# Will this change to a Trainium2 kernel pass its check?

The kernel runs 3 model parts in a row (ditl, mixerb, mamba370) on the 8 cores of one Trainium2 chip. It is written with Tile and Bass and kept as a source tree under src/, which a build step joins into one file. The check builds it, runs it in the instruction-level simulator with the race detector on, and compares the outputs with a reference. The source before the change passes.

## The change

~~~diff
--- a/src/ditl/attention.py
+++ b/src/ditl/attention.py
@@ -1,7 +1,7 @@
 from src.common import exchange
 from src.common.kit import ACT, ALU, AX, bf16, f32
 T_AT, A_AT = (1, 2, 4, 6), (3, 5, 7, 8)
-M_AT, C_AT, X_AT = (1, 2, 3, 5), (4, 6, 9, 10), (8, 12)
+M_AT, C_AT, X_AT = (1, 2, 3, 4), (7, 8, 11, 12), (10, 14)
 T_BANK = (4, 7)
 def scores(k, c, half):
     t, p = k.t, k.pe
@@ -14,8 +14,8 @@
         p.matmul(f32(k, u), lhsT=t.qT[hs, q0:q0 + 128], rhs=t.kT[hs, :], start=True, stop=True).then_inc(k.PE, 1)
     c.pe += 4
     c.scores = c.pe - 3
-def weigh(k, c, half, behind):
-    t, p, v, p0, a0, d0 = k.t, k.pe, k.dve, c.pe, c.act, c.dve
+def weigh(k, c, half, between, behind):
+    t, p, v, a0, d0 = k.t, k.pe, k.dve, c.act, c.dve
     g = lambda n: getattr(t, n + str(half))
     mx, sm, rc, mix, pr, pT = *(g(n) for n in ("mx", "sm", "rc", "mix")), t.pr, t.pT
     def maximum(u):
@@ -57,17 +57,21 @@
         k.pool.wait_ge(k.DVE, d0 + X_AT[i])
         exchange.scatter_tile(k, c, g("mixR")[:, i, :], mix[:, i, :], f"mix{half}{'ab'[i]}")
     for u in range(4):
+        maximum(u)
         exponential(u)
-    c.act = a0 + 4
+    c.act, c.dve = a0 + 4, d0 + 4
+    between(k, c)
     behind(k, c)
-    maximum(0), maximum(1), maximum(2), copied(0), maximum(3), copied(1), normalized(0), copied(2), copied(3), normalized(1)
+    p0 = c.pe
+    copied(0), copied(1), normalized(0), copied(2), copied(3), normalized(1)
     transposed(0), transposed(1), result(0), transposed(2), result(1), transposed(3), result(2), result(3)
-    c.pe, c.dve = p0 + 8, d0 + 12
+    c.pe, c.dve = p0 + 8, d0 + 14
     c.bank[0:4] = [(k.ACT, a0 + 1 + u) for u in range(4)]
-    c.bank[4], c.bank[7], c.bank[6] = (k.DVE, d0 + C_AT[2]), (k.DVE, d0 + C_AT[3]), (k.DVE, d0 + 12)
+    c.bank[4], c.bank[7], c.bank[6] = (k.DVE, d0 + C_AT[2]), (k.DVE, d0 + C_AT[3]), (k.DVE, d0 + 14)
 def prepare(k, c, half):
     t, p, v, a0, d0 = k.t, k.pe, k.dve, c.act, c.dve
     mx, sm = getattr(t, f"mx{half}"), getattr(t, f"sm{half}")
+    k.pe.wait_ge(k.ACT, c.qT0)
     scores(k, c, half)
     for u in range(4):
         v.wait_ge(k.PE, c.scores + u)
--- a/src/ditl/config.py
+++ b/src/ditl/config.py
@@ -4,8 +4,8 @@
 COND, BMA = 0, 8
 BQ, BK, BUP, BO, BDN, BMB = 0, 1, 2, 6, 14, 22
 GATE1, SHIFT2, SCALE2, GATE2 = 0, 8, 16, 24
-L_COND, L_X, L_WMA, L_WK, L_WQ, L_VB, L_PICK, L_WV, L_WMB, L_WO, L_WUP, L_WDN = 0, (1, 2, 3, 4), 5, 6, 7, 8, 9, 10, 11, 12, 13, 14
-ON_ACT = 3
+L_COND, L_X, L_WMA, L_WK, L_WQ, L_VB, L_WV, L_WMB, L_PICK, L_WO, L_WUP, L_WDN = 0, (1, 2, 3, 4), 5, 6, 7, 8, 9, 10, 11, 12, 13, 14
+ON_ACT = 5
 END = 15
 def rows(src, n=None):
     return src.rearrange("(n p) -> n p", p=128)
@@ -26,9 +26,9 @@
         [(t.wk[:], chunks(g("w_k")))],
         [(t.wq[:], chunks(g("w_q")))],
         vec + [(t.bv[:], rows(g("b_v")))],
-        [(t.pick[:, 16:32], t.id[:, bass.ds(pid * 16, 16)])],
         [(t.wv[:], chunks(g("w_v")))],
         [(t.wmB[:], wm[:, :, bass.ds(pid * 512 + 2048, 512)]), (t.vrowB2[:], rows(g("b_mod")[bass.ds(pid * 512 + 2048, 512)]))],
+        [(t.pick[:, 16:32], t.id[:, bass.ds(pid * 16, 16)])],
         [(t.wo[:], chunks(g("w_o")))],
         [(t.wup[:], chunks(g("w_up")))],
         [(t.wdn[:], chunks(g("w_down")))],
--- a/src/ditl/plan.py
+++ b/src/ditl/plan.py
@@ -10,7 +10,7 @@
     ("sg", [128, 8], F32), ("sc", [128, 8], BF16), ("mineA", [128, 2], F32), ("mA", [128, 8, 2], F32), ("mineB", [128, 4], F32), ("mB", [128, 8, 4], F32),
     ("g1", [128, 8], F32), ("st", [128, 4, 2, 6], F32), ("mv", [128, 4, 2], F32), ("ve", [128, 4], F32), ("rs", [128, 4], F32),
     ("mcols", [128, 6, 8], F32), ("mhl", [128, 2, 6, 8], BF16), ("mrows", [128, 6, 256], F32), ("pick", [128, 48], BF16),
-    ("qT", [128, 512], BF16), ("kT", [128, 512], BF16), ("val", [128, 4, 128], BF16),
+    ("bq8", [128, 1], F32), ("qT", [128, 512], BF16), ("kT", [128, 512], BF16), ("val", [128, 4, 128], BF16),
     ("pr", [128, 4, 512], BF16), ("pT", [128, 2, 2, 4, 128], BF16),
 ]
 def of_half(h):
--- a/src/ditl/qkv.py
+++ b/src/ditl/qkv.py
@@ -7,8 +7,10 @@
     k.dve.wait_ge(k.PE, at)
     k.dve.wait_ge(k.DVE, c.vcolB)
     k.dve.tensor_scalar(t.qT[:, half * 256:half * 256 + 256], f32(k, Q, 256), t.vcolB[:, cfg.BQ:cfg.BQ + 1], 0.125, ALU.add, ALU.mult).then_inc(k.DVE, 1)
-    c.dve = c.qT = c.dve + 1
-    c.bank[Q] = (k.DVE, c.dve)
+    k.dve.tensor_scalar(t.bq8[:], t.vcolB[:, cfg.BQ:cfg.BQ + 1], 0.125, None, ALU.mult).then_inc(k.DVE, 1)
+    c.qT, c.bq8 = c.dve + 1, c.dve + 2
+    c.dve += 2
+    c.bank[Q] = (k.DVE, c.qT)
 def keys_and_queries(k, c):
     t, p, p0, a0 = k.t, k.pe, c.pe, c.act
     p.wait_ge(*c.bank[K])
@@ -53,5 +55,9 @@
         mm = p.matmul(f32(k, Q, 256), lhsT=t.wq[:, kk, :], rhs=t.hT[:, kk, 0:256], start=kk == 0, stop=kk == 7)
     mm.then_inc(k.PE, 1)
     c.pe += 1
-    query_bias(k, c, 0, c.pe)
+    k.act.wait_ge(k.PE, c.pe)
+    k.act.wait_ge(k.DVE, c.bq8)
+    k.act.activation(t.qT[:, 0:256], f32(k, Q, 256), ACT.Identity, bias=t.bq8[:], scale=0.125).then_inc(k.ACT, 1)
+    c.act = c.qT0 = c.act + 1
+    c.bank[Q] = (k.ACT, c.act)
 
--- a/src/mixerb/token_mix.py
+++ b/src/mixerb/token_mix.py
@@ -24,18 +24,20 @@
         p.wait_ge(k.ACT, a0 + 1 + j)
         for i in range(2):
             for c0, n in PARTS:
-                mm = p.matmul(acc(i, c0, n), lhsT=wtd[:, j, i * 128:i * 128 + 128], rhs=t.tg[:, j, c0:c0 + n], start=False, stop=j == 2)
+                if j == 0:
+                    p.wait_ge(*c.bank[4 + 2 * i + (c0 > 0)])
+                mm = p.matmul(acc(i, c0, n), lhsT=wtd[:, j, i * 128:i * 128 + 128], rhs=t.tg[:, j, c0:c0 + n], start=j == 0, stop=j == 2)
             if j == 2 or i == 1:
                 mm.then_inc(k.PE, 1)
+    def residual():
+        p.wait_ge(x_arrival, exchange.ARRIVED)
+        for i in range(2):
+            for c0, n in PARTS:
+                q = c0 // 256
+                p.matmul(acc(i, c0, n), lhsT=t.id[:], rhs=tile(x, i)[:, q:q + n // 256, :], start=False, stop=False)
     wait(k, p, cfg.l_tok(b))
-    p.wait_ge(x_arrival, exchange.ARRIVED)
-    for i in range(2):
-        for c0, n in PARTS:
-            q = c0 // 256
-            p.wait_ge(*c.bank[4 + 2 * i + (c0 > 0)])
-            p.matmul(acc(i, c0, n), lhsT=t.id[:], rhs=tile(x, i)[:, q:q + n // 256, :], start=True, stop=False)
     p.wait_ge(getattr(k.X, f"th{b}"), exchange.ARRIVED)
-    up(0), up(1), up(2), down(0), down(1), down(2)
+    up(0), up(1), up(2), down(0), down(1), residual(), down(2)
     k.act.wait_ge(k.DVE, c.vcolM)
     for j in range(3):
         k.act.wait_ge(k.PE, p0 + UP_AT[j])
--- a/src/schedule.py
+++ b/src/schedule.py
@@ -25,16 +25,15 @@
     static = dcfg.loads(k, 0)
     k.at = stream.table([len(b) for b in static + mcfg.loads(k) + bcfg.loads(k, 0)])
     stream.issue(k, k.act, static, 0, dcfg.ON_ACT)
-    stream.issue(k, k.sp, static, dcfg.ON_ACT, dcfg.L_WMA)
     pid = k.sp.partition_id()
     bundles = dcfg.loads(k, pid) + mcfg.loads(k) + bcfg.loads(k, pid)
     def load(first, last, behind):
         k.sp.wait_ge(getattr(k.L, behind), LEFT)
         stream.issue(k, k.sp, bundles, first, last)
-    stream.issue(k, k.sp, bundles, dcfg.L_WMA, dcfg.L_PICK)
+    stream.issue(k, k.sp, bundles, dcfg.L_WMA, dcfg.L_WV)
     ditl_front(k, c)
     k.sp.wait_ge(k.DVE, c.ident)
-    load(dcfg.L_PICK, dcfg.L_WUP, "modA")
+    load(dcfg.L_WV, dcfg.L_WUP, "modA")
     load(dcfg.L_WUP, dcfg.END, "mix1b")
     ditl_back(k, c)
     k.sp.wait_ge(k.PE, c.mod_read)
@@ -81,26 +80,29 @@
     warm.spin(k, c, 2, 7)
     norm1.modulate(k, c)
     qkv.keys_and_queries(k, c)
-    mod.product(k, c, t.wmB, 4, dcfg.L_WMB, 7)
+    attention.scores(k, c, 1)
+    qkv.values(k, c)
+    mod.product(k, c, t.wmB, 4, dcfg.L_WMB, 4)
     c.mod_read = c.pe
+    attention.weigh(k, c, 1, second_modulation, qkv.copy_values)
+def second_modulation(k, c):
+    t = k.t
     mod.columns(k, c, dcfg.L_WMB, t.vrowB2[:], t.vcolB[:, 22:26], 5)
     k.dve.wait_ge(k.DVE, c.dve)
-    mod.send(k, c, t.mineB, t.mB, t.vcolB[:, dcfg.BMB:dcfg.BMB + 4], 7, c.mod_read, "modB")
-    attention.scores(k, c, 1)
-    qkv.values(k, c)
-    attention.weigh(k, c, 1, qkv.copy_values)
+    mod.send(k, c, t.mineB, t.mB, t.vcolB[:, dcfg.BMB:dcfg.BMB + 4], 4, c.mod_read, "modB")
 def ditl_back(k, c):
     bfold.constants(k, c)
+    warm.spin(k, c, 2, 5)
     oproj.own_rows(k, c, 1, 3)
     own = c.pe
+    mod.gathered(k, c)
     qkv.queries(k, c)
-    mod.gathered(k, c)
     mod.along_rows(k, c, mod.GATE1, 2)
     rows1 = (k.ACT, c.act)
     oproj.prepare(k, c, 1, 3, own, rows1)
     mod.along_rows(k, c, mod.SCALE2, 5)
-    warm.spin(k, c, 3, 7)
     oproj.emit(k, c, 1, 5, 3)
+    warm.spin(k, c, 3, 1)
     norm2.statistics(k, c, 1, 2)
     norm2.emit(k, c, 1, 2, 5)
     attention.prepare(k, c, 0)
@@ -117,10 +119,11 @@
     mlp.down(k, c, 1, 0, hid, (0, 1))
     mlp.down(k, c, 1, 1, hid, (4, 5))
     mfold.columns(k, c, 6)
-    mfold.token_rows(k, c, 0, 2)
     oproj.emit(k, c, 0, 7, 6)
     finish.emit(k, c, 1, 1)
     finish.send(k, c, 1)
+    mfold.token_rows(k, c, 0, 2)
+    warm.spin(k, c, 3, 4)
 def mixer(k, c):
     t = k.t
     x, sums, full, arrival = t.y01[:96, :], t.yss1[:96, :], t.y0f1, k.X.y01
@@ -133,17 +136,18 @@
             finish.prepare(k, c, 0)
             mfold.bias(k, c, 0, 5)
             mfold.gain(k, c, 0)
-            warm.spin(k, c, 6, 0)
+            warm.spin(k, c, 8, 0)
         else:
             mlp.down(k, c, 0, 0, c.hid0, (2, 3))
             bfold.vectors(k, c, 3)
             mfold.bias(k, c, 1, 5)
             mfold.gain(k, c, 1)
-            warm.spin(k, c, 4, 0)
         token_mix.emit(k, c, b, full, arrival)
         if b == 1:
             bfold.diagonals(k, c)
+        warm.spin(k, c, 7, 2)
         channel_norm.emit(k, c, b)
+        warm.spin(k, c, 2, 2)
         channel_mlp.emit(k, c, b)
         if b == 0:
             mlp.up(k, c, 0, (4, 5))
~~~

## Review

The diff moves the load order, the attention counts, the query bias in queries onto the activation engine and the residual matmul of the token mix. Which files does src hold?

~~~text
$ wc -l src/*
    1 src/NAME
  206 src/build.py
   28 src/common/arena.py
   14 src/common/exchange.py
   21 src/common/kit.py
   30 src/common/ownernorm.py
   14 src/common/ownersum.py
   43 src/common/setup.py
   20 src/common/stream.py
    6 src/common/warm.py
  115 src/ditl/attention.py
   35 src/ditl/config.py
   22 src/ditl/finish.py
   42 src/ditl/mlp.py
   82 src/ditl/modulation.py
   55 src/ditl/norm1.py
   22 src/ditl/norm2.py
   49 src/ditl/oproj.py
   23 src/ditl/plan.py
   56 src/ditl/qkv.py
   32 src/main.py
   23 src/mamba370/config.py
   35 src/mamba370/conv.py
   87 src/mamba370/decay.py
   56 src/mamba370/fold.py
    9 src/mamba370/gate.py
   38 src/mamba370/link.py
   37 src/mamba370/mix.py
   55 src/mamba370/out.py
   17 src/mamba370/plan.py
   32 src/mamba370/rms.py
   71 src/mixerb/channel_mlp.py
   60 src/mixerb/channel_norm.py
   31 src/mixerb/config.py
   53 src/mixerb/fold.py
   14 src/mixerb/plan.py
   47 src/mixerb/token_mix.py
   10 src/mixerb/token_norm.py
  202 src/schedule.py
 1793 total
~~~

The listing showed 39 files in src, with src/schedule.py at 202 lines and src/ditl/attention.py at 115. In which order does the old schedule call the phases the change moves?

~~~text
$ cat -n src/schedule.py | sed -n '1,80p'
1	from src.common import setup, stream, warm
2	from src.common.arena import end_of
3	from src.common.exchange import ARRIVED, LEFT
4	from src.common.kit import ALU, start_counts
5	from src.ditl import attention, config as dcfg, finish, mlp, modulation as mod, norm1, norm2, oproj, plan as dplan, qkv
6	from src.mamba370 import config as bcfg, conv, decay, fold as bfold, gate, link, mix, out as bout, plan as bplan, rms
7	from src.mixerb import channel_mlp, channel_norm, config as mcfg, fold as mfold, plan as mplan, token_mix, token_norm
8	RA = (0, dplan.MODULATION)
9	RL = (0, bplan.LATE)
10	RT = (6144, mplan.ROWS)
11	R0 = (end_of(RA), setup.REGION + dplan.WEIGHTS + dplan.SMALL)
12	R1 = (end_of(R0), dplan.EARLY)
13	RM = (end_of(R0), mplan.ACTS)
14	R2 = (max(end_of(R1), end_of(RM)), dplan.of_half(1) + dplan.of_half(0))
15	R3 = (end_of(R2), dplan.RESULT + mplan.WEIGHTS + bplan.WEIGHTS)
16	RB = (R2[0], bplan.ACTS)
17	REGIONS = [RA, RL, RT, R0, R1, RM, R2, R3, RB]
18	ARRIVALS = ["modA", "modB", "mix1a", "mix1b", "mix0a", "mix0b", "h21", "h20", "rs1a", "rs1b", "rs0a", "rs0b", "y01", "y00",
19	            "th0", "th1", "c0a", "c0b", "c1a", "c1b", "xn0", "xn1", "xT", "ba", "bb", "y2"]
20	GATES = ["modA", "mix1b", "h21", "th0"]
21	def emit(k):
22	    c = start_counts(k)
23	    c.wcu = [0, 0]
24	    t = k.t
25	    static = dcfg.loads(k, 0)
26	    k.at = stream.table([len(b) for b in static + mcfg.loads(k) + bcfg.loads(k, 0)])
27	    stream.issue(k, k.act, static, 0, dcfg.ON_ACT)
28	    stream.issue(k, k.sp, static, dcfg.ON_ACT, dcfg.L_WMA)
29	    pid = k.sp.partition_id()
30	    bundles = dcfg.loads(k, pid) + mcfg.loads(k) + bcfg.loads(k, pid)
31	    def load(first, last, behind):
32	        k.sp.wait_ge(getattr(k.L, behind), LEFT)
33	        stream.issue(k, k.sp, bundles, first, last)
34	    stream.issue(k, k.sp, bundles, dcfg.L_WMA, dcfg.L_PICK)
35	    ditl_front(k, c)
36	    k.sp.wait_ge(k.DVE, c.ident)
37	    load(dcfg.L_PICK, dcfg.L_WUP, "modA")
38	    load(dcfg.L_WUP, dcfg.END, "mix1b")
39	    ditl_back(k, c)
40	    k.sp.wait_ge(k.PE, c.mod_read)
41	    load(mcfg.FIRST, mcfg.l_down(0), "h21")
42	    x = mixer(k, c)
43	    load(mcfg.l_down(0), len(bundles), "th0")
44	    mamba(k, c, x)
45	    e = k.pool
46	    for n in ("y01", "y00", "xn1", "y2"):
47	        e.wait_ge(getattr(k.X, n), ARRIVED)
48	    e.wait_ge(k.sent, c.sent)
49	    e.wait_ge(k.DVE, c.dve)
50	    e.wait_ge(k.ACT, c.act)
51	    e.wait_ge(k.PE, c.pe)
52	    e.nop().then_inc(k.end, 1)
53	    stored = {"y0f1": "y01", "y0f0": "y00", "y1f": "xn1", "y2f": "y2"}
54	    done = {(getattr(k.X, x), ARRIVED): [getattr(t, n)[:]] for n, x in stored.items()}
55	    done[(k.end, 1)] = [getattr(t, n)[:] for n in vars(t) if n not in stored] + [k.banks[:]]
56	    return done
57	def ditl_front(k, c):
58	    t = k.t
59	    setup.first(k, c)
60	    setup.rest(k, c)
61	    mod.silu_cond(k, c)
62	    norm1.stats_on_act(k, c, 0)
63	    norm1.stats(k, c, 1)
64	    g = c.pool
65	    norm1.stats(k, c, 2)
66	    mod.product(k, c, t.wmA, 2, dcfg.L_WMA, 4)
67	    at = c.pe
68	    mod.columns(k, c, dcfg.L_WMA, t.vrowA2[:], t.vcolA[:, 8:10], 5)
69	    k.dve.wait_ge(k.DVE, c.dve)
70	    mod.send(k, c, t.mineA, t.mA, t.vcolA[:, dcfg.BMA:dcfg.BMA + 2], 4, at, "modA")
71	    norm1.scale(k, c, 0, g - 1, ALU.add)
72	    warm.spin(k, c, 2, 7)
73	    norm1.scale(k, c, 1, g)
74	    warm.spin(k, c, 2, 7)
75	    norm1.stats(k, c, 3)
76	    norm1.scale(k, c, 2, g + 1)
77	    warm.spin(k, c, 3, 7)
78	    norm1.scale(k, c, 3, g + 2)
79	    mod.columns(k, c, dcfg.L_VB, t.vrowB[:], t.vcolB[:, 0:22], 5)
80	    c.vcolB = c.dve
~~~

Which calls follow in lines 80 to 159, around ditl_back and the mixer?

~~~text
$ cat -n src/schedule.py | sed -n '80,159p'
80	    c.vcolB = c.dve
81	    warm.spin(k, c, 2, 7)
82	    norm1.modulate(k, c)
83	    qkv.keys_and_queries(k, c)
84	    mod.product(k, c, t.wmB, 4, dcfg.L_WMB, 7)
85	    c.mod_read = c.pe
86	    mod.columns(k, c, dcfg.L_WMB, t.vrowB2[:], t.vcolB[:, 22:26], 5)
87	    k.dve.wait_ge(k.DVE, c.dve)
88	    mod.send(k, c, t.mineB, t.mB, t.vcolB[:, dcfg.BMB:dcfg.BMB + 4], 7, c.mod_read, "modB")
89	    attention.scores(k, c, 1)
90	    qkv.values(k, c)
91	    attention.weigh(k, c, 1, qkv.copy_values)
92	def ditl_back(k, c):
93	    bfold.constants(k, c)
94	    oproj.own_rows(k, c, 1, 3)
95	    own = c.pe
96	    qkv.queries(k, c)
97	    mod.gathered(k, c)
98	    mod.along_rows(k, c, mod.GATE1, 2)
99	    rows1 = (k.ACT, c.act)
100	    oproj.prepare(k, c, 1, 3, own, rows1)
101	    mod.along_rows(k, c, mod.SCALE2, 5)
102	    warm.spin(k, c, 3, 7)
103	    oproj.emit(k, c, 1, 5, 3)
104	    norm2.statistics(k, c, 1, 2)
105	    norm2.emit(k, c, 1, 2, 5)
106	    attention.prepare(k, c, 0)
107	    oproj.own_rows(k, c, 0, 5)
108	    oproj.prepare(k, c, 0, 5, c.pe, rows1)
109	    mod.along_rows(k, c, mod.GATE2, 6)
110	    c.rows2 = (k.ACT, c.act)
111	    finish.prepare(k, c, 1)
112	    attention.transposes(k, c)
113	    warm.spin(k, c, 2, 5)
114	    mlp.up(k, c, 1, (2, 3))
115	    hid = c.hid
116	    attention.results(k, c, 0)
117	    mlp.down(k, c, 1, 0, hid, (0, 1))
118	    mlp.down(k, c, 1, 1, hid, (4, 5))
119	    mfold.columns(k, c, 6)
120	    mfold.token_rows(k, c, 0, 2)
121	    oproj.emit(k, c, 0, 7, 6)
122	    finish.emit(k, c, 1, 1)
123	    finish.send(k, c, 1)
124	def mixer(k, c):
125	    t = k.t
126	    x, sums, full, arrival = t.y01[:96, :], t.yss1[:96, :], t.y0f1, k.X.y01
127	    for b in mcfg.BLOCKS:
128	        if b == 0:
129	            norm2.statistics(k, c, 0, 2)
130	        token_norm.emit(k, c, b, x, sums, 3)
131	        if b == 0:
132	            norm2.emit(k, c, 0, 2, 7)
133	            finish.prepare(k, c, 0)
134	            mfold.bias(k, c, 0, 5)
135	            mfold.gain(k, c, 0)
136	            warm.spin(k, c, 6, 0)
137	        else:
138	            mlp.down(k, c, 0, 0, c.hid0, (2, 3))
139	            bfold.vectors(k, c, 3)
140	            mfold.bias(k, c, 1, 5)
141	            mfold.gain(k, c, 1)
142	            warm.spin(k, c, 4, 0)
143	        token_mix.emit(k, c, b, full, arrival)
144	        if b == 1:
145	            bfold.diagonals(k, c)
146	        channel_norm.emit(k, c, b)
147	        channel_mlp.emit(k, c, b)
148	        if b == 0:
149	            mlp.up(k, c, 0, (4, 5))
150	            c.hid0 = c.hid
151	            mfold.token_rows(k, c, 1, 2)
152	        else:
153	            mlp.down(k, c, 0, 1, c.hid0, (4, 5))
154	        channel_mlp.owner(k, c, b, 3)
155	        x, sums = getattr(t, f"xn{b}")[:], getattr(t, f"xss{b}")[:]
156	        full, arrival = (t.xA, t.y1f)[b], getattr(k.X, f"xn{b}")
157	        if b == 0:
158	            channel_mlp.send(k, c, b, full)
159	    return x
~~~

Lines 57 to 159 show the call order, with the queries before mod.gathered in ditl_back. How does attention count on its engines, and which memory does each piece read?

~~~text
$ cat -n src/ditl/attention.py | sed -n '1,80p'
1	from src.common import exchange
2	from src.common.kit import ACT, ALU, AX, bf16, f32
3	T_AT, A_AT = (1, 2, 4, 6), (3, 5, 7, 8)
4	M_AT, C_AT, X_AT = (1, 2, 3, 5), (4, 6, 9, 10), (8, 12)
5	T_BANK = (4, 7)
6	def scores(k, c, half):
7	    t, p = k.t, k.pe
8	    p.wait_ge(k.ACT, c.kT)
9	    p.wait_ge(k.DVE, c.qT)
10	    for u in range(4):
11	        i, hs = u // 2, slice(u % 2 * 64, u % 2 * 64 + 64)
12	        q0 = half * 256 + i * 128
13	        p.wait_ge(*c.bank[u])
14	        p.matmul(f32(k, u), lhsT=t.qT[hs, q0:q0 + 128], rhs=t.kT[hs, :], start=True, stop=True).then_inc(k.PE, 1)
15	    c.pe += 4
16	    c.scores = c.pe - 3
17	def weigh(k, c, half, behind):
18	    t, p, v, p0, a0, d0 = k.t, k.pe, k.dve, c.pe, c.act, c.dve
19	    g = lambda n: getattr(t, n + str(half))
20	    mx, sm, rc, mix, pr, pT = *(g(n) for n in ("mx", "sm", "rc", "mix")), t.pr, t.pT
21	    def maximum(u):
22	        v.wait_ge(k.PE, c.scores + u)
23	        v.tensor_reduce(mx[:, u:u + 1], f32(k, u), AX.X, ALU.max, negate=True).then_inc(k.DVE, 1)
24	    def exponential(u):
25	        k.act.wait_ge(k.DVE, d0 + M_AT[u])
26	        k.act.activation(pr[:, u, :], f32(k, u), ACT.Exp, bias=mx[:, u:u + 1], accum_out=sm[:, u:u + 1]).then_inc(k.ACT, 1)
27	    def transposed(u):
28	        p.wait_ge(k.ACT, a0 + 1 + u)
29	        p.wait_ge(*(c.bank[T_BANK[u]] if u < 2 else (k.DVE, d0 + C_AT[u - 2])))
30	        for kt in range(4):
31	            mm = p.transpose(bf16(k, T_BANK[u % 2])[:, kt * 128:kt * 128 + 128], pr[:, u, kt * 128:kt * 128 + 128], t.id[:])
32	        mm.then_inc(k.PE, 1)
33	    def copied(u):
34	        v.wait_ge(k.PE, p0 + T_AT[u])
35	        if u >= 2:
36	            v.wait_ge(k.PE, p0 + A_AT[u - 2])
37	        v.tensor_copy(pT[:, 0, u % 2].rearrange("p t c -> p (t c)"), bf16(k, T_BANK[u % 2], 512)).then_inc(k.DVE, 1)
38	    def result(u):
39	        if u == 0:
40	            p.wait_ge(k.ACT, c.val)
41	            p.wait_ge(*c.bank[6])
42	        p.wait_ge(k.DVE, d0 + C_AT[u])
43	        if u == 2:
44	            p.wait_ge(k.DVE, d0 + X_AT[0])
45	        hs = slice(u % 2 * 64, u % 2 * 64 + 64)
46	        for kt in range(4):
47	            mm = p.matmul(f32(k, 6)[:, u * 64:u * 64 + 64], lhsT=pT[:, 0, u % 2, kt, :], rhs=t.val[:, kt, hs], start=kt == 0, stop=kt == 3)
48	        mm.then_inc(k.PE, 1)
49	    def normalized(i):
50	        s = slice(2 * i, 2 * i + 2)
51	        v.wait_ge(k.ACT, a0 + 2 * i + 2)
52	        v.reciprocal(rc[:, s], sm[:, s]).then_inc(k.DVE, 1)
53	        v.wait_ge(k.DVE, d0 + X_AT[i] - 1)
54	        v.wait_ge(k.PE, p0 + A_AT[2 * i + 1])
55	        v.tensor_tensor(mix[:, i, :].rearrange("p (h e) -> p h e", h=2), f32(k, 6)[:, i * 128:i * 128 + 128].rearrange("p (h e) -> p h e", h=2),
56	                        rc[:, s].unsqueeze(2).to_broadcast([128, 2, 64]), ALU.mult).then_inc(k.DVE, 1)
57	        k.pool.wait_ge(k.DVE, d0 + X_AT[i])
58	        exchange.scatter_tile(k, c, g("mixR")[:, i, :], mix[:, i, :], f"mix{half}{'ab'[i]}")
59	    for u in range(4):
60	        exponential(u)
61	    c.act = a0 + 4
62	    behind(k, c)
63	    maximum(0), maximum(1), maximum(2), copied(0), maximum(3), copied(1), normalized(0), copied(2), copied(3), normalized(1)
64	    transposed(0), transposed(1), result(0), transposed(2), result(1), transposed(3), result(2), result(3)
65	    c.pe, c.dve = p0 + 8, d0 + 12
66	    c.bank[0:4] = [(k.ACT, a0 + 1 + u) for u in range(4)]
67	    c.bank[4], c.bank[7], c.bank[6] = (k.DVE, d0 + C_AT[2]), (k.DVE, d0 + C_AT[3]), (k.DVE, d0 + 12)
68	def prepare(k, c, half):
69	    t, p, v, a0, d0 = k.t, k.pe, k.dve, c.act, c.dve
70	    mx, sm = getattr(t, f"mx{half}"), getattr(t, f"sm{half}")
71	    scores(k, c, half)
72	    for u in range(4):
73	        v.wait_ge(k.PE, c.scores + u)
74	        v.tensor_reduce(mx[:, u:u + 1], f32(k, u), AX.X, ALU.max, negate=True).then_inc(k.DVE, 1)
75	        k.act.wait_ge(k.DVE, d0 + 1 + u)
76	        k.act.activation(t.pr[:, u, :], f32(k, u), ACT.Exp, bias=mx[:, u:u + 1], accum_out=sm[:, u:u + 1]).then_inc(k.ACT, 1)
77	        c.bank[u] = (k.ACT, a0 + 1 + u)
78	    c.act, c.dve = a0 + 4, d0 + 4
79	    c.early = (a0 + 1, c.pe + 1)
80	def transposes(k, c):
~~~

Which banks, engines and counts does the query and key code use?

~~~text
$ cat -n src/ditl/qkv.py | sed -n '1,56p'
1	from src.common.kit import ACT, ALU, f32
2	from src.common.stream import wait
3	from src.ditl import config as cfg
4	K, V, Q = 4, 5, 6
5	def query_bias(k, c, half, at):
6	    t = k.t
7	    k.dve.wait_ge(k.PE, at)
8	    k.dve.wait_ge(k.DVE, c.vcolB)
9	    k.dve.tensor_scalar(t.qT[:, half * 256:half * 256 + 256], f32(k, Q, 256), t.vcolB[:, cfg.BQ:cfg.BQ + 1], 0.125, ALU.add, ALU.mult).then_inc(k.DVE, 1)
10	    c.dve = c.qT = c.dve + 1
11	    c.bank[Q] = (k.DVE, c.dve)
12	def keys_and_queries(k, c):
13	    t, p, p0, a0 = k.t, k.pe, c.pe, c.act
14	    p.wait_ge(*c.bank[K])
15	    p.wait_ge(*c.bank[Q])
16	    wait(k, p, cfg.L_WK)
17	    wait(k, p, cfg.L_WQ)
18	    for kk in range(8):
19	        p.wait_ge(k.DVE, c.hT + kk)
20	        mk = p.matmul(f32(k, K), lhsT=t.wk[:, kk, :], rhs=t.hT[:, kk, :], start=kk == 0, stop=kk == 7)
21	        mq = p.matmul(f32(k, Q, 256), lhsT=t.wq[:, kk, :], rhs=t.hT[:, kk, 256:512], start=kk == 0, stop=kk == 7)
22	    mk.then_inc(k.PE, 1)
23	    mq.then_inc(k.PE, 1)
24	    k.act.wait_ge(k.PE, p0 + 1)
25	    k.act.wait_ge(k.DVE, c.vcolB)
26	    k.act.activation(t.kT[:], f32(k, K), ACT.Identity, bias=t.vcolB[:, cfg.BK:cfg.BK + 1]).then_inc(k.ACT, 1)
27	    c.pe, c.act = p0 + 2, a0 + 1
28	    c.kT = a0 + 1
29	    c.bank[K] = (k.ACT, a0 + 1)
30	    query_bias(k, c, 1, p0 + 2)
31	def values(k, c):
32	    t, p = k.t, k.pe
33	    p.wait_ge(*c.bank[V])
34	    wait(k, p, cfg.L_WV)
35	    wait(k, p, cfg.L_VB)
36	    for tt in range(4):
37	        out = f32(k, V)[:, tt * 128:tt * 128 + 128]
38	        p.matmul(out, lhsT=t.ones[0:1, :], rhs=t.bv[:], start=tt == 0, stop=False)
39	        for kk in range(8):
40	            mm = p.matmul(out, lhsT=t.hT[:, kk, tt * 128:tt * 128 + 128], rhs=t.wv[:, kk, :], start=False, stop=kk == 7 and tt == 3)
41	    mm.then_inc(k.PE, 1)
42	    c.pe = c.values = c.pe + 1
43	def copy_values(k, c):
44	    t = k.t
45	    k.act.wait_ge(k.PE, c.values)
46	    k.act.copy(t.val[:].rearrange("p t c -> p (t c)"), f32(k, V)).then_inc(k.ACT, 1)
47	    c.act = c.val = c.act + 1
48	    c.bank[V] = (k.ACT, c.act)
49	def queries(k, c):
50	    t, p = k.t, k.pe
51	    p.wait_ge(*c.bank[Q])
52	    for kk in range(8):
53	        mm = p.matmul(f32(k, Q, 256), lhsT=t.wq[:, kk, :], rhs=t.hT[:, kk, 0:256], start=kk == 0, stop=kk == 7)
54	    mm.then_inc(k.PE, 1)
55	    c.pe += 1
56	    query_bias(k, c, 0, c.pe)
~~~

Which banks, counts and semaphores do mod.product, mod.columns, mod.send, mod.gathered and mod.along_rows use?

~~~text
$ cat -n src/ditl/modulation.py | sed -n '1,80p'
1	from src.common import exchange
2	from src.common.kit import ACT, ALU, bf16, f32
3	from src.common.stream import wait
4	from src.ditl import config as cfg
5	def silu_cond(k, c):
6	    t, p0, a0, d0 = k.t, c.pe, c.act, c.dve
7	    wait(k, k.pe, cfg.L_COND)
8	    k.pe.wait_ge(k.DVE, c.ident)
9	    k.pe.transpose(bf16(k, 5, 8), t.vrowA[:], t.id[:8, :8]).then_inc(k.PE, 1)
10	    k.dve.wait_ge(k.PE, p0 + 1)
11	    k.dve.tensor_copy(t.vcolA[:, 0:8], bf16(k, 5, 8)).then_inc(k.DVE, 1)
12	    cond = t.vcolA[:, cfg.COND:cfg.COND + 8]
13	    k.act.wait_ge(k.DVE, d0 + 1)
14	    k.act.activation(t.sg[:], cond, ACT.Tanh, scale=0.5).then_inc(k.ACT, 1)
15	    k.dve.wait_ge(k.ACT, a0 + 1)
16	    k.dve.tensor_scalar(t.sg[:], t.sg[:], 0.5, 0.5, ALU.mult, ALU.add).then_inc(k.DVE, 1)
17	    k.dve.wait_ge(k.DVE, d0 + 2)
18	    k.dve.tensor_tensor(t.sc[:], t.sg[:], cond, ALU.mult).then_inc(k.DVE, 1)
19	    c.pe, c.act, c.dve = p0 + 1, a0 + 1, d0 + 3
20	    c.sc = d0 + 3
21	    c.bank[5] = (k.DVE, d0 + 1)
22	def columns(k, c, load, src, dst, bank):
23	    n = src.shape[0]
24	    wait(k, k.pe, load)
25	    k.pe.wait_ge(*c.bank[bank])
26	    k.pe.transpose(bf16(k, bank, n), src, k.t.id[:n, :n]).then_inc(k.PE, 1)
27	    k.dve.wait_ge(k.PE, c.pe + 1)
28	    k.dve.tensor_copy(dst, bf16(k, bank, n)).then_inc(k.DVE, 1)
29	    c.pe, c.dve = c.pe + 1, c.dve + 1
30	    c.bank[bank] = (k.DVE, c.dve)
31	def product(k, c, w, n, load, bank):
32	    wait(k, k.pe, load)
33	    k.pe.wait_ge(k.DVE, c.sc)
34	    k.pe.wait_ge(*c.bank[bank])
35	    for m in range(n):
36	        for kk in range(8):
37	            mm = k.pe.matmul(f32(k, bank)[:, m:m + 1], lhsT=w[:, kk, m * 128:m * 128 + 128], rhs=k.t.sc[:, kk:kk + 1], start=kk == 0, stop=kk == 7)
38	    mm.then_inc(k.PE, 1)
39	    c.pe += 1
40	def send(k, c, mine, every, bias, bank, at, name):
41	    n = mine.shape[1]
42	    k.dve.wait_ge(k.PE, at)
43	    k.dve.tensor_tensor(mine[:], f32(k, bank, n), bias, ALU.add).then_inc(k.DVE, 1)
44	    c.dve += 1
45	    c.bank[bank] = (k.DVE, c.dve)
46	    k.pool.wait_ge(k.DVE, c.dve)
47	    exchange.gather_slots(k, c, every[:], mine[:], name)
48	GATE1, GATE1_BIAS, SCALE2, SHIFT2, GATE2, GATE2_BIAS = range(6)
49	def gathered(k, c):
50	    t, v, d0 = k.t, k.dve, c.dve
51	    mB = t.mB[:].rearrange("p r n -> p (r n)")
52	    at = lambda j: mB[:, j:j + 8]
53	    v.wait_ge(k.X.modB, exchange.ARRIVED)
54	    v.wait_ge(k.DVE, c.vcolB)
55	    v.tensor_copy(t.mcols[:, GATE1, :], at(cfg.GATE1)).then_inc(k.DVE, 1)
56	    v.tensor_tensor(t.mcols[:, GATE1_BIAS, :], at(cfg.GATE1), t.vcolB[:, cfg.BO:cfg.BO + 8], ALU.mult).then_inc(k.DVE, 1)
57	    v.tensor_scalar(t.mcols[:, SCALE2, :], at(cfg.SCALE2), 1.0, None, ALU.add).then_inc(k.DVE, 1)
58	    v.tensor_copy(t.mcols[:, SHIFT2, :], at(cfg.SHIFT2)).then_inc(k.DVE, 1)
59	    v.tensor_copy(t.mcols[:, GATE2, :], at(cfg.GATE2)).then_inc(k.DVE, 1)
60	    v.tensor_tensor(t.mcols[:, GATE2_BIAS, :], at(cfg.GATE2), t.vcolB[:, cfg.BDN:cfg.BDN + 8], ALU.mult).then_inc(k.DVE, 1)
61	    v.wait_ge(k.DVE, d0 + 6)
62	    v.tensor_copy(t.mhl[:, 0], t.mcols[:]).then_inc(k.DVE, 1)
63	    v.wait_ge(k.DVE, d0 + 7)
64	    v.tensor_tensor(t.mhl[:, 1], t.mcols[:], t.mhl[:, 0], ALU.subtract).then_inc(k.DVE, 1)
65	    c.dve = c.mcols = d0 + 8
66	def along_rows(k, c, first, bank):
67	    t = k.t
68	    k.pe.wait_ge(k.DVE, c.mcols)
69	    k.pe.wait_ge(*c.bank[bank])
70	    for n in range(2):
71	        for f in range(2):
72	            at = n * 256 + f * 128
73	            for term in range(2):
74	                for q in range(4):
75	                    col = t.mhl[:, term, first + n, 2 * q + f:2 * q + f + 1]
76	                    mm = k.pe.matmul(k.banks[32 * q:32 * q + 32, bank, at:at + 128], lhsT=col.to_broadcast([128, 32]), rhs=t.id[:], start=term == 0, stop=term == 1)
77	    mm.then_inc(k.PE, 1)
78	    c.pe += 1
79	    k.act.wait_ge(k.PE, c.pe)
80	    k.act.copy(t.mrows[:, first:first + 2, :].rearrange("p n c -> p (n c)"), f32(k, bank)).then_inc(k.ACT, 1)
~~~

Attention and query lines show qkv.values filling bank V, 5, at src/ditl/qkv.py lines 33 to 42, freed by copy_values at lines 45 to 48; mod.columns takes a bank argument and waits on c.bank of it. The change calls columns with bank 5 before copy_values: hazard one. Further hazards: counts, load order, residual matmuls. Which lines in src read or set the entries of c.bank, and does any besides copy_values record a release of bank 5 between qkv.values and weigh?

~~~text
$ grep -rnE 'c\.bank' src
src/ditl/norm1.py:37:    k.pe.wait_ge(*c.bank[n])
src/ditl/norm1.py:44:    c.bank[n] = (k.ACT, c.act)
src/ditl/norm2.py:12:    p.wait_ge(*c.bank[bt])
src/ditl/norm2.py:20:    c.bank[bt] = (k.ACT, c.act)
src/ditl/mlp.py:12:        p.wait_ge(*(c.bank[b] if m < 2 else (k.ACT, a0 + m - 1)))
src/ditl/mlp.py:21:    c.bank[banks[0]], c.bank[banks[1]] = (k.ACT, a0 + 3), (k.ACT, a0 + 4)
src/ditl/mlp.py:27:        p.wait_ge(*c.bank[b])
src/ditl/mlp.py:39:    c.bank[banks[0]], c.bank[banks[1]] = (k.ACT, c.act), (k.DVE, c.dve)
src/ditl/finish.py:19:    c.bank[bank] = (k.DVE, d0 + 1)
src/ditl/attention.py:13:        p.wait_ge(*c.bank[u])
src/ditl/attention.py:29:        p.wait_ge(*(c.bank[T_BANK[u]] if u < 2 else (k.DVE, d0 + C_AT[u - 2])))
src/ditl/attention.py:41:            p.wait_ge(*c.bank[6])
src/ditl/attention.py:66:    c.bank[0:4] = [(k.ACT, a0 + 1 + u) for u in range(4)]
src/ditl/attention.py:67:    c.bank[4], c.bank[7], c.bank[6] = (k.DVE, d0 + C_AT[2]), (k.DVE, d0 + C_AT[3]), (k.DVE, d0 + 12)
src/ditl/attention.py:77:        c.bank[u] = (k.ACT, a0 + 1 + u)
src/ditl/attention.py:83:        p.wait_ge(*c.bank[T_BANK[b]])
src/ditl/attention.py:98:        c.bank[T_BANK[i]] = (k.DVE, d0 + 2 * i + 1)
src/ditl/attention.py:99:    p.wait_ge(*c.bank[6])
src/ditl/attention.py:115:    c.bank[6] = (k.DVE, c.dve)
src/ditl/qkv.py:11:    c.bank[Q] = (k.DVE, c.dve)
src/ditl/qkv.py:14:    p.wait_ge(*c.bank[K])
src/ditl/qkv.py:15:    p.wait_ge(*c.bank[Q])
src/ditl/qkv.py:29:    c.bank[K] = (k.ACT, a0 + 1)
src/ditl/qkv.py:33:    p.wait_ge(*c.bank[V])
src/ditl/qkv.py:48:    c.bank[V] = (k.ACT, c.act)
src/ditl/qkv.py:51:    p.wait_ge(*c.bank[Q])
src/ditl/modulation.py:21:    c.bank[5] = (k.DVE, d0 + 1)
src/ditl/modulation.py:25:    k.pe.wait_ge(*c.bank[bank])
src/ditl/modulation.py:30:    c.bank[bank] = (k.DVE, c.dve)
src/ditl/modulation.py:34:    k.pe.wait_ge(*c.bank[bank])
src/ditl/modulation.py:45:    c.bank[bank] = (k.DVE, c.dve)
src/ditl/modulation.py:69:    k.pe.wait_ge(*c.bank[bank])
src/ditl/modulation.py:82:    c.bank[bank] = (k.ACT, c.act)
src/ditl/oproj.py:10:    p.wait_ge(*c.bank[bank])
src/ditl/oproj.py:24:    c.bank[bank] = (k.DVE, c.dve)
src/ditl/oproj.py:28:    p.wait_ge(*c.bank[bt])
src/ditl/oproj.py:38:    p.wait_ge(*c.bank[bo])
src/ditl/oproj.py:49:    c.bank[bt], c.bank[bo] = (k.ACT, a0 + 2), (k.DVE, d0 + 1)
src/mixerb/channel_mlp.py:15:        p.wait_ge(*(c.bank[4 + w] if w < 2 else (k.ACT, a0 + GELU_AT[(w - 2) // 3][(w - 2) % 3])))
src/mixerb/channel_mlp.py:22:            p.wait_ge(*c.bank[FIRST[i] + n])
(94 lines in all)
~~~

The change's bank 5 call at modulation.py lines 24 to 26 waits on c.bank[5], which the 40 printed lines, apart from line 30 in that call itself, set outside copy_values only before values or in later phases; the list of 94 lines is cut. Which counts, banks and tiles does the old token mix use around the residual and the down matmuls?

~~~text
$ cat -n src/mixerb/token_mix.py | sed -n '1,47p'
1	from src.common import exchange
2	from src.common.kit import ACT, wide
3	from src.common.stream import wait
4	from src.mixerb import config as cfg
5	UP_AT = (1, 2, 3)
6	PARTS = ((0, 512), (512, 256))
7	def emit(k, c, b, x, x_arrival):
8	    t, p, p0, a0 = k.t, k.pe, c.pe, c.act
9	    wtu, wtd = getattr(t, f"wtu{b}"), getattr(t, f"wtd{b}")
10	    tile = lambda a, i: a[:].rearrange("p (q i) c -> p i q c", i=2)[:, i]
11	    acc = lambda i, c0, n: wide(k, 4 + 2 * i, 768)[:, c0:c0 + n]
12	    def up(j):
13	        if j < 2:
14	            p.wait_ge(*c.bank[2 * j])
15	            p.wait_ge(*c.bank[2 * j + 1])
16	        else:
17	            p.wait_ge(k.ACT, a0 + 1)
18	        for i in range(2):
19	            for c0, n in PARTS:
20	                q = c0 // 256
21	                mm = p.matmul(wide(k, 2 * (j % 2), 768)[:, c0:c0 + n], lhsT=wtu[:, i, j * 128:j * 128 + 128], rhs=tile(t.hA, i)[:, q:q + n // 256, :], start=i == 0, stop=i == 1)
22	        mm.then_inc(k.PE, 1)
23	    def down(j):
24	        p.wait_ge(k.ACT, a0 + 1 + j)
25	        for i in range(2):
26	            for c0, n in PARTS:
27	                mm = p.matmul(acc(i, c0, n), lhsT=wtd[:, j, i * 128:i * 128 + 128], rhs=t.tg[:, j, c0:c0 + n], start=False, stop=j == 2)
28	            if j == 2 or i == 1:
29	                mm.then_inc(k.PE, 1)
30	    wait(k, p, cfg.l_tok(b))
31	    p.wait_ge(x_arrival, exchange.ARRIVED)
32	    for i in range(2):
33	        for c0, n in PARTS:
34	            q = c0 // 256
35	            p.wait_ge(*c.bank[4 + 2 * i + (c0 > 0)])
36	            p.matmul(acc(i, c0, n), lhsT=t.id[:], rhs=tile(x, i)[:, q:q + n // 256, :], start=True, stop=False)
37	    p.wait_ge(getattr(k.X, f"th{b}"), exchange.ARRIVED)
38	    up(0), up(1), up(2), down(0), down(1), down(2)
39	    k.act.wait_ge(k.DVE, c.vcolM)
40	    for j in range(3):
41	        k.act.wait_ge(k.PE, p0 + UP_AT[j])
42	        col = cfg.PER_BLOCK * b + cfg.BTU + j
43	        k.act.activation(t.tg[:, j, :], wide(k, 2 * (j % 2), 768), ACT.Gelu_apprx_tanh, bias=t.vcolM[:, col:col + 1]).then_inc(k.ACT, 1)
44	    c.pe, c.act = p0 + 7, a0 + 3
45	    c.acc = p0 + 6
46	    c.bank[0] = c.bank[1] = (k.ACT, a0 + 3)
47	    c.bank[2] = c.bank[3] = (k.ACT, a0 + 2)
~~~

Does main.py place the kernel under Tile's automatic ordering, or do its own waits order it?

~~~text
$ cat -n src/main.py | sed -n '1,32p'
1	from src import schedule
2	from src.common import arena, kit, stream
3	from src.common.exchange import ARRIVED
4	C8 = ("core_a", "core_b", "hbm")
5	def input_shard_spec():
6	    cols, rows, vec = (None, C8), (C8, None), (C8,)
7	    spec = {}
8	    for n in ("q", "k", "v"):
9	        spec["ditl_w_" + n], spec["ditl_b_" + n] = cols, vec
10	    spec |= {"ditl_w_up": cols, "ditl_b_up": vec, "ditl_w_down": rows}
11	    for b in "01":
12	        spec |= {f"mixerb_w_c{b}up": cols, f"mixerb_b_c{b}up": vec, f"mixerb_w_c{b}down": rows}
13	    spec |= {"mamba370_w_z": cols, "mamba370_dt_bias": vec, "mamba370_a_log": vec, "mamba370_skip": vec,
14	             "mamba370_w_dt": cols, "mamba370_g_o": vec, "mamba370_w_o": rows}
15	    return spec
16	def store(nc, dst, full):
17	    dst = dst.rearrange("(i p) (q c) -> p q i c", p=128, c=256)
18	    src = full[:].rearrange("p (q i) c -> p q i c", i=2)
19	    for i in range(2):
20	        nc.sync.dma_start(out=dst[:, :, i, :], in_=src[:, :, i, :])
21	def tile_stack_ditl_mixerb_mamba370_kernel(tc, ins, outs):
22	    nc = tc.nc
23	    with arena.open_arena(nc, schedule.REGIONS) as (t, banks):
24	        k = kit.open_kit(tc, ins, t, banks, schedule.ARRIVALS, schedule.GATES)
25	        k.ld, k.sent, k.end = stream.open_ring(k), tc.alloc_semaphore("sent"), tc.alloc_semaphore("end")
26	        done = {}
27	        with tc.tile_critical(name="layers", done=done):
28	            done.update(schedule.emit(k))
29	        store(nc, outs[0][256:512, :], t.y0f1)
30	        store(nc, outs[0][0:256, :], t.y0f0)
31	        store(nc, outs[1], t.y1f)
32	        store(nc, outs[2], t.y2f)
~~~

main.py shows a tile_critical block, so likely the explicit waits order it. Which lines of the library source speak of a race check?

~~~text
$ grep -rnE '[Rr]ace.?(detect|check|condition)|detect_race|data race' lib/concourse
(library or docs, not printed)
~~~

Which lines of src read the tile pick or wait for its load?

~~~text
$ grep -rnE 'L_PICK|t\.pick|mod_read|c\.qT|c\.ident' src
src/ditl/config.py:7:L_COND, L_X, L_WMA, L_WK, L_WQ, L_VB, L_PICK, L_WV, L_WMB, L_WO, L_WUP, L_WDN = 0, (1, 2, 3, 4), 5, 6, 7, 8, 9, 10, 11, 12, 13, 14
src/ditl/config.py:29:        [(t.pick[:, 16:32], t.id[:, bass.ds(pid * 16, 16)])],
src/ditl/attention.py:9:    p.wait_ge(k.DVE, c.qT)
src/ditl/qkv.py:10:    c.dve = c.qT = c.dve + 1
src/ditl/modulation.py:8:    k.pe.wait_ge(k.DVE, c.ident)
src/ditl/oproj.py:8:    wait(k, p, cfg.L_PICK)
src/ditl/oproj.py:15:            mm = p.matmul(k.banks[32 * q:32 * q + 32, bank, :256], lhsT=t.pick[:, 16 - 16 * i:48 - 16 * i], rhs=t.x[:, 2 * half + i, q * 256:q * 256 + 256], start=i == 0, stop=i == 1)
src/schedule.py:34:    stream.issue(k, k.sp, bundles, dcfg.L_WMA, dcfg.L_PICK)
src/schedule.py:36:    k.sp.wait_ge(k.DVE, c.ident)
src/schedule.py:37:    load(dcfg.L_PICK, dcfg.L_WUP, "modA")
src/schedule.py:40:    k.sp.wait_ge(k.PE, c.mod_read)
src/schedule.py:85:    c.mod_read = c.pe
src/schedule.py:88:    mod.send(k, c, t.mineB, t.mB, t.vcolB[:, dcfg.BMB:dcfg.BMB + 4], 7, c.mod_read, "modB")
src/common/warm.py:4:    k.pe.wait_ge(k.DVE, c.ident)
src/common/setup.py:22:    c.dve = c.ident = d0 + 2
src/common/setup.py:42:    v.memset(t.pick[:], 0.0).then_inc(k.DVE, 1)
~~~

lib/concourse/race_detector.pyi line 2 is where the library search points for the race code. What does that stub say it compares, and does it cover PSUM?

~~~text
$ cat -n lib/concourse/race_detector.pyi | sed -n '1,80p'
(library or docs, not printed)
~~~

The stub's PsumBankConflict covers, among other cases, unordered accesses by two engines to one PSUM bank inside the same 32-partition quadrant, reads included. Which result does the run of the changed kernel give, and does it report the unordered use of bank 5?

## Verdict

1. The change moves mod.columns for vrowB2 into second_modulation, which weigh runs as between, after qkv.values and before copy_values.
2. Before, columns used bank 5 first; values then waited for c.bank[5] (qkv.py line 33), and copy_values freed it (line 48).
3. Now values fills bank 5 without changing c.bank[5]. The columns transpose waits on the older entry (modulation.py line 25), set by the columns of L_VB. The ACT copy waits for c.values (qkv.py line 45), which comes before the transpose. No wait orders the PE write to bank 5 against the ACT read. This weighs most and likely fires: PsumBankConflict in race_detector.pyi describes it, and the value columns can be overwritten.
4. Attention counts close: four maxima, two modulation increments, then copies at 7, 8, 11, 12 and products at 10, 14.
5. Query bias closes: bq8 has its DVE wait, and prepare waits for ACT c.qT0.
6. Loads close: pick stays behind modA, and own_rows waits for L_PICK by name (oproj.py line 8).
7. Token mix closes: down(0) starts each part after its bank wait, the residual adds no increment, and down(2) stops.

Forecast: data race.

## The check

~~~text
tile_stack_ditl_mixerb_mamba370.py: 37 modules, 1641 lines
E   concourse.bass_interp.WorkerRaceCondition: Worker process crashed during simulation: 1 (exit code 1), 2 (exit code 1), 3 (exit code 1), 4 (exit code 1), 5 (exit code 1), 6 (exit code 1), 7 (exit code 1), 8 (exit code 1)
E   Worker 1 raised bass_rust.PsumBankConflict: PSUM bank conflict (core 0): Activation READ(banks) and the earlier PE WRITE(banks) both use PSUM bank 5, partitions 0-31, and nothing orders them: the earlier instruction is PE instruction #149 and engine Activation is only synchronized with PE instructions through #116. Two engines may not access one 2048-byte PSUM bank within the same 32-partition quadrant at the same time, reads included and whether or not their bytes overlap (here partitions 0-127 on PE and 0-127 on Activation): the bank is one single-ported RAM per partition and the hardware does not arbitrate. On trn2 the NEFF runs to completion and NRT reports TRAINIUM_NC_ERROR_TYPE_PSUM_COLLISION (NRT_EXEC_COMPLETED_WITH_ERR, code 1004), a colliding read can return corrupted data and a colliding Activation or DVE write is mostly dropped; measured for every pairing of a PE write, an Activation read or write and a DVE read or write in one block, clean across quadrants and across banks. Order the two with a semaphore wait, or put them on different banks. (neuron-cc's scheduler fen
E   Prior Instruction I-640 :  PE Matmult wait:S[count_dve]>=40 out=[dt.bfloat16@banks_set+5120:[[8192, 128], [1, 4]]] in=[dt.bfloat16@timed_kernel/id_101_set:[[128, 4], [1, 4]], dt.bfloat16@timed_kernel/vrowB2_124_set:[[128, 4], [1, 128]]] start_tensor_calc=True stop_tensor_calc=True is_transpose=True tile_size=(32, 128) tile_position=(0, 0)  update:S[count_pe]++1 layer=timed_kernel
E   Current Instruction I-649 : ACT TensorCopy wait:S[count_pe]>=15 out=[dt.bfloat16@timed_kernel/val_146_set:[[512, 128], [1, 512]]] in=[dt.float32@banks_set+2560:[[4096, 128], [1, 512]]]  update:S[count_act]++1 layer=timed_kernel
E   Prior WRITE AP: PhysicalAccessPattern(ap=[[8192, 128], [1, 4]], offset=5120, dtype=dt.bfloat16, dynamic_ap_info=None, memref='banks', memsetref='banks_set', shape_register=None, bass_ap=None)
E   Current READ AP: PhysicalAccessPattern(ap=[[4096, 128], [1, 512]], offset=2560, dtype=dt.float32, dynamic_ap_info=None, memref='banks', memsetref='banks_set', shape_register=None, bass_ap=None)
E   Prior Instruction Traceback:
E     File "test_sim_stack_ditl_mixerb_mamba370.py", line 1161, in test_tile_stack_ditl_mixerb_mamba370
E       _rtest()
E     File "test_sim_stack_ditl_mixerb_mamba370.py", line 867, in test_tile_stack_ditl_mixerb_mamba370
E       _ret = tile_stack_ditl_mixerb_mamba370_kernel(tc, ins, outs)
E     File "src/main.py:28, in tile_stack_ditl_mixerb_mamba370_kernel
E       done.update(schedule__emit(k))
E     File "src/schedule.py:34, in schedule__emit
E       schedule__ditl_front(k, c)
E     File "src/schedule.py:87, in schedule__ditl_front
E       ditl_attention__weigh(k, c, 1, schedule__second_modulation, ditl_qkv__copy_values)
E     File "src/ditl/attention.py:63, in ditl_attention__weigh
E       between(k, c)
E     File "src/schedule.py:90, in schedule__second_modulation
E       ditl_modulation__columns(k, c, ditl_config__L_WMB, t.vrowB2[:], t.vcolB[:, 22:26], 5)
E     File "src/ditl/modulation.py:26, in ditl_modulation__columns
E       k.pe.transpose(common_kit__bf16(k, bank, n), src, k.t.id[:n, :n]).then_inc(k.PE, 1)
E   Current Instruction Traceback:
E     File "test_sim_stack_ditl_mixerb_mamba370.py", line 1161, in test_tile_stack_ditl_mixerb_mamba370
E       _rtest()
E     File "test_sim_stack_ditl_mixerb_mamba370.py", line 867, in test_tile_stack_ditl_mixerb_mamba370
E       _ret = tile_stack_ditl_mixerb_mamba370_kernel(tc, ins, outs)
E     File "src/main.py:28, in tile_stack_ditl_mixerb_mamba370_kernel
E       done.update(schedule__emit(k))
E     File "src/schedule.py:34, in schedule__emit
E       schedule__ditl_front(k, c)
E     File "src/schedule.py:87, in schedule__ditl_front
E       ditl_attention__weigh(k, c, 1, schedule__second_modulation, ditl_qkv__copy_values)
E     File "src/ditl/attention.py:64, in ditl_attention__weigh
E       behind(k, c)
E     File "src/ditl/qkv.py:48, in ditl_qkv__copy_values
E       k.act.copy(t.val[:].rearrange("p t c -> p (t c)"), common_kit__f32(k, ditl_qkv__V)).then_inc(k.ACT, 1)
E   (The other workers' errors are in this exception's `raised`, and on stderr.)
1 failed
~~~

## Finding the cause

The run reported the bank 5 conflict: the PE transpose of vrowB2, schedule.py line 90, against the ACT read in copy_values, qkv.py line 48. With the diff's mod.send on bank 4, the bank 7 setters printed are in weigh and after it, and transposed(1) waits on its entry. Does the columns transpose on bank 7 clear the conflict, and does another error follow?

The message names PE instruction I-640, the transpose of vrowB2, writing bank 5, and ACT instruction I-649, the copy from bank 5 into val, with nothing ordering them. qkv.values fills bank 5 and leaves c.bank[5] alone; copy_values sets it after its copy. The change runs second_modulation as between at src/ditl/attention.py line 63, before behind at line 64, so mod.columns at src/schedule.py line 90 reads the old c.bank[5], and its bank wait is for DVE count 40. The ACT copy waits for PE count 15, the end of values, which precedes the transpose. The transpose can therefore overwrite values still to be copied. The moved columns call with bank 5 set it off.

~~~diff
--- a/src/schedule.py
+++ b/src/schedule.py
@@ -87,7 +87,7 @@
     attention.weigh(k, c, 1, second_modulation, qkv.copy_values)
 def second_modulation(k, c):
     t = k.t
-    mod.columns(k, c, dcfg.L_WMB, t.vrowB2[:], t.vcolB[:, 22:26], 5)
+    mod.columns(k, c, dcfg.L_WMB, t.vrowB2[:], t.vcolB[:, 22:26], 7)
     k.dve.wait_ge(k.DVE, c.dve)
     mod.send(k, c, t.mineB, t.mB, t.vcolB[:, dcfg.BMB:dcfg.BMB + 4], 4, c.mod_read, "modB")
 def ditl_back(k, c):
~~~

The check likely passes. Bank 7 holds only output of PE warm spins at that point, columns records its DVE copy in c.bank[7], and transposed(1) waits for that entry before it writes bank 7. Bank 5 then stays untouched until copy_values has read it.

~~~text
tile_stack_ditl_mixerb_mamba370.py: 37 modules, 1641 lines
Relative error of output 0 in the simulator: 2.310e-03
Relative error of output 1 in the simulator: 5.215e-03
Relative error of output 2 in the simulator: 6.860e-03
1 passed
~~~

## Why

In src/ditl/attention.py the changed weigh calls second_modulation (between) before copy_values (behind). By then qkv.values has been issued into bank 5 without updating c.bank[5], which copy_values sets in src/ditl/qkv.py. The mod.columns transpose of vrowB2, given bank 5 in src/schedule.py, therefore took its bank wait from an older entry, count_dve at 40. The Activation copy into val waited for count_pe at 15, the end of values, before that transpose. The run raised PsumBankConflict, naming this PE write and this Activation read of bank 5 with nothing ordering them. With the single edit moving columns to bank 7, the check passed.

In these runs, columns of vrowB2 in bank 5 between values and copy_values failed, while in bank 5 ahead of values, as in the source before the change, and in bank 7 between them, it held.

Read before the verdict: src/schedule.py:1-80, src/schedule.py:80-159, src/ditl/attention.py:1-80, src/ditl/qkv.py:1-56, src/ditl/modulation.py:1-80, src/mixerb/token_mix.py:1-47, src/main.py:1-32, lib/concourse/race_detector.pyi:1-80.
